# Will this change to a Trainium2 kernel pass its check?

The kernel runs 3 model parts in a row (wavlm, owsm, tinymoe) on the 8 cores of one Trainium2 chip. It is written with Tile and Bass and kept as a source tree under src/, which a build step joins into one file. The check builds it, runs it in the instruction-level simulator with the race detector on, and compares the outputs with a reference. The source before the change passes.

## The change

~~~diff
--- a/src/owsm/gate.py
+++ b/src/owsm/gate.py
@@ -29,6 +29,7 @@
     ctx, nc, flags = work.ctx, work.nc, work.flags
     ut, chan = ctx["o_ut"], ctx["o_chan32"]
     flags.wait(nc.tensor, ("normalised", 1))
+    flags.wait(nc.tensor, ("values", 1))
     for i, side in enumerate(("dve", "act")):
         ps = work.spare[i][:].bitcast(BF16)[:, 0:TOKENS].rearrange("p (t x) -> p t x", t=TT)
         for t in range(TT):
--- a/src/schedule.py
+++ b/src/schedule.py
@@ -69,9 +69,9 @@
     o_attention.queries_keys(ctx)
     w_handover.send(ctx, 1)
     o_attention.attend(ctx, {
-        0: [o_attention.values], 1: [gate.statistics], 2: [gate.normalise], 3: [gate.turn],
-        4: [lambda w: gate.convolve(w, 0)], 5: [lambda w: gate.product(w, 0), lambda w: gate.convolve(w, 1)],
-        6: [lambda w: gate.product(w, 1)]})
+        0: [gate.statistics, o_attention.values], 1: [gate.normalise, gate.turn],
+        2: [lambda w: gate.convolve(w, 0), lambda w: gate.product(w, 0)],
+        3: [lambda w: gate.convolve(w, 1), lambda w: gate.product(w, 1)]})
     gate.send(ctx, 0)
     gate.send(ctx, 1)
     o_attention.send_head(ctx, 0)
~~~

## Review

The diff moves gate.statistics, normalise, turn, convolve and product to earlier hook indices in src/schedule.py and adds a wait on ("values", 1) to a function of src/owsm/gate.py. This read of gate.py from its top asks what each gate function reads, writes, waits for and raises, and which function received the new wait.

~~~text
$ cat -n src/owsm/gate.py | sed -n '1,75p'
1	from src.common.ctx import ALU, BF16, F32
2	from src.common.exchange import GATHER
3	from src.common.matmul import accumulate, affine, transpose
4	from src.owsm.config import EPS, HALF, PAD, TAPS, TOKENS, TT
5	def clear_pads(ctx):
6	    ctx.nc.gpsimd.memset(ctx.new("o_ut")[:], 0.0)
7	    ctx.nc.gpsimd.memset(ctx.new("o_pair")[:], 0.0)
8	def statistics(work):
9	    ctx, nc, flags, small = work.ctx, work.nc, work.flags, work.ctx["o_stats"]
10	    for t in range(TT):
11	        last = nc.vector.bn_aggr(small[:, 2 * t : 2 * t + 2], ctx["o_gsr"][:, :, 6 * t : 6 * t + 6])
12	    r, var = small[:, 8 : 8 + TT], small[:, 1 : 2 * TT : 2]
13	    shifted = nc.gpsimd.tensor_scalar(r, var, 1.0, EPS, ALU.mult, ALU.add)
14	    flags.hold(shifted, flags.set("aggregated", last))
15	    root = nc.gpsimd.tensor_tensor(r, r, ctx["minus_half"][:, 0:TT], ALU.pow)
16	    flags.set("root", flags.hold(root, flags.set("shifted", shifted)))
17	    flags.finish("aggregated", ctx["o_gsr"])
18	    flags.finish("root", ctx["minus_half"])
19	def normalise(work):
20	    ctx, nc, flags, small = work.ctx, work.nc, work.flags, work.ctx["o_stats"]
21	    gn = ctx.new("o_gn")
22	    for t in range(TT):
23	        out = nc.vector.tensor_scalar(gn[:, t, :], ctx["o_gate"][:, t, :], small[:, 2 * t : 2 * t + 1], small[:, 8 + t : 9 + t], ALU.subtract, ALU.mult)
24	        if t == 0:
25	            flags.hold(out, ("root", 1))
26	    flags.set("normalised", out)
27	    flags.finish("normalised", small, ctx["o_gate"])
28	def turn(work):
29	    ctx, nc, flags = work.ctx, work.nc, work.flags
30	    ut, chan = ctx["o_ut"], ctx["o_chan32"]
31	    flags.wait(nc.tensor, ("normalised", 1))
32	    for i, side in enumerate(("dve", "act")):
33	        ps = work.spare[i][:].bitcast(BF16)[:, 0:TOKENS].rearrange("p (t x) -> p t x", t=TT)
34	        for t in range(TT):
35	            last = transpose(nc, ps[:, t, :], ctx["o_gn"][:, t, i:HALF:2], ctx["ident"][:])
36	        turned = flags.set("gate_in", last)
37	        dst = ut[:, i, PAD : PAD + TOKENS].rearrange("p (t x) -> p t x", t=TT)
38	        out = affine(nc, side, dst, ps, chan[:, 0, i : i + 1], chan[:, 1, i : i + 1])
39	        flags.set(f"{side}_gate", flags.hold(out, turned))
40	        flags.finish(f"{side}_gate", chan, ut)
41	    flags.finish("gate_in", ctx["o_gn"], ctx["ident"])
42	def convolve(work, i):
43	    ctx, nc, flags = work.ctx, work.nc, work.flags
44	    flags.wait(nc.tensor, (("dve_gate", "act_gate")[i], 1))
45	    taps = [(ctx["o_diag"][:, i, j, :], ctx["o_ut"][:, i, j : j + TOKENS]) for j in range(TAPS)]
46	    flags.set("conv", accumulate(nc, work.spare[i][:], taps))
47	    flags.finish("conv", ctx["o_diag"], ctx["o_ut"])
48	def product(work, i):
49	    ctx, nc, flags, ps, au = work.ctx, work.nc, work.flags, work.spare[i], work.ctx.new(f"o_au{i}")
50	    flags.set(f"product{i}", flags.hold(nc.vector.tensor_tensor(au[:], ps[:], ctx["o_at"][:, i, :], ALU.mult), ("conv", i + 1)))
51	    flags.finish(f"product{i}", au, ps, ctx["o_at"])
52	def send(ctx, i):
53	    ctx.exchange.send(ctx["o_aur"][:, i, :, :], ctx[f"o_au{i}"][:], GATHER)
~~~

The new wait stands in gate.turn, whose transposes write work.spare[0] and work.spare[1] (lines 32-35); convolve writes work.spare[i] and product reads it and o_at. From the names o_attention.values and attend in the diff, this look at src/owsm/attention.py asks where values writes, what raises "values", and how the hooks are handed on.

~~~text
$ cat -n src/owsm/attention.py | sed -n '1,75p'
1	from src.common.attend import MIX, Attention
2	from src.common.ctx import ALU, BF16, F32
3	from src.common.exchange import GATHER
4	from src.common.matmul import accumulate, affine, transpose
5	from src.owsm.config import HEAD, HEADS, KT, SCALE, TOKENS, TT
6	from src.owsm.constants import B_K, B_Q, B_V
7	def queries_keys(ctx):
8	    nc, h, w, b = ctx.nc, ctx["o_h"], ctx["o_wqkv"], ctx["o_bcols"]
9	    banks = ctx.arena.banks(1, 2)
10	    qps, kps = (banks.take((128, TOKENS), F32, n) for n in "qk")
11	    for i, ps in enumerate((qps, kps)):
12	        accumulate(nc, ps[:], [(w[:, i, k, :], h[:, k, :]) for k in range(KT)])
13	    nc.vector.tensor_scalar(ctx.new("o_qt")[:], qps[:], b[:, B_Q : B_Q + 1], SCALE, ALU.add, ALU.mult)
14	    affine(nc, "act", ctx.new("o_kt")[:], kps[:], bias=b[:, B_K : B_K + 1])
15	    nc.gpsimd.memset(ctx.new("o_v")[:], 1.0)
16	def values(work):
17	    ctx, nc, flags, h, w, v = work.ctx, work.nc, work.flags, work.ctx["o_h"], work.ctx["o_wqkv"], work.ctx["o_v"]
18	    ps = work.spare[0]
19	    for t in range(TT):
20	        mm = accumulate(nc, ps[:, 128 * t : 128 * (t + 1)], [(h[:, k, 128 * t : 128 * (t + 1)], w[:, 2, k, :]) for k in range(KT)])
21	    out = affine(nc, "act", v[:, :, :, 0:HEAD], ps[:].rearrange("p (t h e) -> p t h e", t=TT, e=HEAD))
22	    flags.set("values", flags.hold(out, flags.set("v_in", mm)))
23	    flags.finish("v_in", h, w)
24	    flags.finish("values", v)
25	def tiles(ctx):
26	    mix, rel, v = ctx.new("o_mix"), ctx["o_rel"], ctx["o_v"]
27	    for h in range(HEADS):
28	        rows = slice(HEAD * h, HEAD * (h + 1))
29	        for j in range(TT):
30	            first = 128 * (TT - 1 - j)
31	            yield dict(q=ctx["o_qt"][rows, 128 * j : 128 * (j + 1)], k=ctx["o_kt"][rows, :], bias=rel[:, h, first : first + TOKENS],
32	                       v=[v[:, r, h, :] for r in range(TT)], out=mix[:, j, rows])
33	def turned_view(bank):
34	    return bank[:].bitcast(BF16)[:, 0:TOKENS].rearrange("p (t x) -> p t x", t=TT)
35	def turn_head(work, h):
36	    ctx, nc, flags, rows = work.ctx, work.nc, work.flags, slice(HEAD * h, HEAD * (h + 1))
37	    mixt = ctx.new(f"o_mixt{h}")
38	    ps = turned_view(work.spare[h])
39	    flags.wait(nc.tensor, (f"product{h}", 1))
40	    for i in (TT * h + TT - 2, TT * h + TT - 1):
41	        flags.wait(nc.tensor, work.written[i])
42	    for j in range(TT):
43	        last = transpose(nc, ps[rows, j, :], ctx["o_mix"][:, j, rows], ctx["ident"][:])
44	    turned = flags.set("head", last)
45	    out = affine(nc, "dve", mixt[rows, :], ps[rows].rearrange("p j t -> p (j t)"), bias=ctx["o_bcols"][rows, B_V : B_V + 1])
46	    flags.set(f"head{h}", flags.hold(out, turned))
47	    flags.finish(f"head{h}", mixt, work.spare[h], ctx["o_bcols"])
48	    flags.finish("head", ctx["o_mix"], ctx["ident"])
49	def send_head(ctx, h):
50	    rows = slice(HEAD * h, HEAD * (h + 1))
51	    ctx.exchange.send(ctx["o_mixr"][rows], ctx[f"o_mixt{h}"][rows, :], GATHER)
52	def attend(ctx, gate_steps):
53	    ctx.new("o_stats")
54	    inputs = [ctx[n] for n in ("o_qt", "o_kt", "o_rel", "o_v")]
55	    work = Attention(ctx, "o", list(tiles(ctx)), inputs, ctx["o_mix"], ((0, 1, 2), (3, 4), (5,)),
56	                     "aggregated shifted root normalised gate_in dve_gate act_gate conv product0 product1 head head0 head1")
57	    work.spare = [ctx.arena.bank(b, (128, TOKENS), F32, "spare") for b in (6, 7)]
58	    between = {step: [*more] for step, more in gate_steps.items()}
59	    for h in range(HEADS):
60	        between.setdefault(TT * (h + 1) - 1 + MIX, []).append(lambda w, h=h: turn_head(w, h))
61	    work.run(between)
~~~

values writes spare[0] on the tensor engine, affine "act" reads it and raises "values" (lines 16-24); turn_head reuses spare[h] and waits for product{h} on nc.tensor (line 39); spare is banks 6 and 7 (line 57). From the import in line 1, this look at src/common/attend.py asks where between hooks run among the tiles' instructions, and how flags wait, hold and finish.

~~~text
$ cat -n src/common/attend.py | sed -n '1,80p'
1	from src.common.ctx import BF16, F32
2	from src.common.matmul import accumulate, affine, transpose
3	from src.common.softmax import exp_rows, minus_max
4	from src.common.sync import Flags
5	TURN, MIX = 2, 3
6	SIDES = ("dve", "act")
7	class Attention:
8	    def __init__(self, ctx, name, tiles, inputs, out, banks, more=""):
9	        arena, self.ctx, self.nc, self.work = ctx.arena, ctx, ctx.nc, tiles
10	        self.keys = tiles[0]["k"].shape[-1]
11	        self.kt = self.keys // 128
12	        s, t, o = banks
13	        self.s = [arena.bank(b, (128, self.keys), F32, "s") for b in s]
14	        self.t = [arena.bank(b, (128, self.kt, 128), BF16, "pt") for b in t]
15	        self.o = [arena.bank(b, (128, 65), F32, "o") for b in o]
16	        self.p = [ctx.new(f"{name}_p{i}") for i in range(3)]
17	        self.pt = [ctx.new(f"{name}_pt{i}") for i in range(3)]
18	        self.soft = ctx.new(f"{name}_soft")
19	        self.flags = Flags(ctx, "scored maximum exp turned dve act mixed inverse dve_out act_out v_in values " + more)
20	        self.inputs, self.out, self.copied, self.written = inputs, out, {}, {}
21	    def col(self, c, i):
22	        at = c * len(self.work) + i
23	        return self.soft[:, at : at + 1]
24	    def scores(self, i):
25	        w, s, flags = self.work[i], self.s[i % len(self.s)], self.flags
26	        scored = flags.set("scored", accumulate(self.nc, s[:], [(self.ctx["flip"][:], w["bias"]), (w["q"], w["k"])]))
27	        flags.set("maximum", flags.hold(minus_max(self.nc, self.col(0, i), s[:]), scored))
28	    def exp(self, i):
29	        flags, p = self.flags, self.p[i % 3]
30	        flags.set("exp", flags.hold(exp_rows(self.nc, p[:], self.s[i % len(self.s)][:], self.col(0, i)), ("maximum", i + 1)))
31	    def turn(self, i):
32	        flags, p, ps, pt = self.flags, self.p[i % 3], self.t[i % 2], self.pt[i % 3]
33	        flags.wait(self.nc.tensor, ("exp", i + 1))
34	        for r in range(self.kt):
35	            last = transpose(self.nc, ps[:, r, :], p[:, 128 * r : 128 * (r + 1)], self.ctx["ident"][:])
36	        side, turned = SIDES[i % 2], flags.set("turned", last)
37	        self.copied[i] = flags.set(side, flags.hold(affine(self.nc, side, pt[:], ps[:]), turned))
38	    def mix(self, i):
39	        flags, w, pt, o = self.flags, self.work[i], self.pt[i % 3], self.o[i % len(self.o)]
40	        if i == 0:
41	            flags.wait(self.nc.tensor, ("values", flags.counts["values"]))
42	        flags.wait(self.nc.tensor, self.copied[i])
43	        if i >= len(self.o):
44	            flags.wait(self.nc.tensor, self.written[i - len(self.o)])
45	        mixed = flags.set("mixed", accumulate(self.nc, o[:], [(pt[:, r, :], w["v"][r]) for r in range(self.kt)]))
46	        inverse = flags.set("inverse", flags.hold(self.nc.vector.reciprocal(self.col(1, i), o[:, 64:65]), mixed))
47	        side = SIDES[1 - i % 2]
48	        out = affine(self.nc, side, w["out"], o[:, 0:64], scale=self.col(1, i))
49	        self.written[i] = flags.set(f"{side}_out", flags.hold(out, inverse))
50	    def run(self, between=None):
51	        n, flags, done = len(self.work), self.flags, {}
52	        with self.ctx.tc.tile_critical(name="attend", done=done):
53	            for i in range(n + MIX):
54	                if i < n:
55	                    self.scores(i)
56	                if 0 <= i - TURN < n:
57	                    self.turn(i - TURN)
58	                if 0 <= i - MIX < n:
59	                    self.mix(i - MIX)
60	                if i < n:
61	                    self.exp(i)
62	                for more in (between or {}).get(i, ()):
63	                    more(self)
64	            flags.finish("scored", self.ctx["flip"], *self.inputs)
65	            flags.finish("exp", *self.s)
66	            flags.finish("turned", *self.p)
67	            flags.finish("mixed", self.ctx["ident"], *self.pt, *self.inputs)
68	            for side in SIDES:
69	                flags.finish(side, *self.t)
70	                flags.finish(f"{side}_out", self.out, self.soft, *self.o)
71	            flags.done(done)
~~~

Hooks run after exp(i) inside one tile_critical (lines 52-63), and mix(0), which waits for "values" at line 41, now comes after gate.turn in program order. Hazards named: spare[0] overwritten by gate.turn, flag counts, engine order, SBUF tiles made earlier, inputs of the hooks. From Flags in line 4, what do set, hold, wait, finish and done do in src/common/sync.py?

~~~text
$ cat -n src/common/sync.py | sed -n '1,70p'
1	class Flags:
2	    def __init__(self, ctx, names):
3	        names, pool = names.split(), ctx.semaphores
4	        pool += [ctx.tc.alloc_semaphore(f"flag{i}") for i in range(len(pool), len(names))]
5	        self.sems = dict(zip(names, pool))
6	        self.counts = dict.fromkeys(self.sems, 0)
7	        self.tiles = {n: [] for n in self.sems}
8	    def set(self, name, instruction):
9	        instruction.then_inc(self.sems[name], 1)
10	        self.counts[name] += 1
11	        return name, self.counts[name]
12	    def wait(self, engine, event):
13	        name, value = event
14	        engine.wait_ge(self.sems[name], value)
15	    def hold(self, instruction, event):
16	        name, value = event
17	        instruction.wait_op(self.sems[name], value, "sem-ge")
18	        return instruction
19	    def finish(self, name, *tiles):
20	        self.tiles[name] += [t[:] for t in tiles]
21	    def done(self, into):
22	        for name, sem in self.sems.items():
23	            if self.counts[name]:
24	                into[(sem, self.counts[name])] = self.tiles[name]
~~~

The attention lines did not show where the tiles of the hooks lie in SBUF or who writes o_at, o_gsr, o_gate, o_diag and o_chan32. From the tile names in gate.py, this grep asks for each place in src/ where these tiles, and the tiles o_gn, o_ut, o_au and o_stats, are placed, written or read.

~~~text
$ grep -rnE 'o_(gn|ut|au|aur|stats|gsr|gate|at|diag|chan32|au\{i\}|au0|au1)\b|o_au' src
src/schedule.py:24:EARLY, LATE = "w_all1 o_nr o_gsr o_mixr o_aur".split(), "o_mgr o_n2r o_x2r o_first o_mdr w_all0 o_all t_partr".split()
src/owsm/local_in.py:15:    out, gs = ctx.new("o_gate"), ctx.new("o_gs")
src/owsm/local_in.py:19:    ctx.exchange.send(ctx["o_gsr"][:], gs[:], GATHER)
src/owsm/local_in.py:21:    nc, h, w, at = ctx.nc, ctx["o_h"], ctx["o_win"], ctx.new("o_at")
src/owsm/constants.py:17:    nc.vector.tensor_copy(ctx.new("o_chan32")[:], ctx["o_chan"][:])
src/owsm/constants.py:22:    nc, ident, cols, diag, mdiag = ctx.nc, ctx["ident"], ctx["o_tapcols"], ctx.new("o_diag"), ctx.new("o_mdiag")
src/owsm/gate.py:6:    ctx.nc.gpsimd.memset(ctx.new("o_ut")[:], 0.0)
src/owsm/gate.py:9:    ctx, nc, flags, small = work.ctx, work.nc, work.flags, work.ctx["o_stats"]
src/owsm/gate.py:11:        last = nc.vector.bn_aggr(small[:, 2 * t : 2 * t + 2], ctx["o_gsr"][:, :, 6 * t : 6 * t + 6])
src/owsm/gate.py:17:    flags.finish("aggregated", ctx["o_gsr"])
src/owsm/gate.py:20:    ctx, nc, flags, small = work.ctx, work.nc, work.flags, work.ctx["o_stats"]
src/owsm/gate.py:21:    gn = ctx.new("o_gn")
src/owsm/gate.py:23:        out = nc.vector.tensor_scalar(gn[:, t, :], ctx["o_gate"][:, t, :], small[:, 2 * t : 2 * t + 1], small[:, 8 + t : 9 + t], ALU.subtract, ALU.mult)
src/owsm/gate.py:27:    flags.finish("normalised", small, ctx["o_gate"])
src/owsm/gate.py:30:    ut, chan = ctx["o_ut"], ctx["o_chan32"]
src/owsm/gate.py:35:            last = transpose(nc, ps[:, t, :], ctx["o_gn"][:, t, i:HALF:2], ctx["ident"][:])
src/owsm/gate.py:41:    flags.finish("gate_in", ctx["o_gn"], ctx["ident"])
src/owsm/gate.py:45:    taps = [(ctx["o_diag"][:, i, j, :], ctx["o_ut"][:, i, j : j + TOKENS]) for j in range(TAPS)]
src/owsm/gate.py:47:    flags.finish("conv", ctx["o_diag"], ctx["o_ut"])
src/owsm/gate.py:49:    ctx, nc, flags, ps, au = work.ctx, work.nc, work.flags, work.spare[i], work.ctx.new(f"o_au{i}")
src/owsm/gate.py:50:    flags.set(f"product{i}", flags.hold(nc.vector.tensor_tensor(au[:], ps[:], ctx["o_at"][:, i, :], ALU.mult), ("conv", i + 1)))
src/owsm/gate.py:51:    flags.finish(f"product{i}", au, ps, ctx["o_at"])
src/owsm/gate.py:53:    ctx.exchange.send(ctx["o_aur"][:, i, :, :], ctx[f"o_au{i}"][:], GATHER)
src/owsm/plan.py:21:        Buf("o_chan32", (128, 2, 2), F32, "w_out", "o_attn"),
src/owsm/plan.py:27:        Buf("o_diag", (128, 2, TAPS, 128), BF16, "w_up", "o_attn"),
src/owsm/plan.py:37:        Buf("o_at", (128, 2, TOKENS), BF16, "o_local", "o_attn"),
src/owsm/plan.py:38:        Buf("o_gate", (128, TT, HALF), F32, "o_local", "o_attn"),
src/owsm/plan.py:40:        Buf("o_gsr", (128, 8, 6 * TT), F32, "w_hand", "o_attn"),
src/owsm/plan.py:46:        Buf("o_stats", (128, 16), F32, "o_attn", "o_attn"),
src/owsm/plan.py:51:        Buf("o_gn", (128, TT, HALF), BF16, "o_attn", "o_attn"),
src/owsm/plan.py:52:        Buf("o_ut", (128, 2, TOKENS + 2 * PAD), BF16, "w_hand", "o_attn"),
src/owsm/plan.py:53:        *(Buf(f"o_au{i}", (128, TOKENS), BF16, "o_attn", "o_branch") for i in range(2)),
src/owsm/plan.py:54:        Buf("o_aur", (128, 2, 8, TOKENS), BF16, "w_hand", "o_branch"),
src/owsm/attention.py:53:    ctx.new("o_stats")
src/owsm/branch.py:11:    accumulate(ctx.nc, ps[:], [(ctx["o_wout"][:, r, i, :], ctx["o_aur"][:, i, r, :]) for i in range(2) for r in range(8)])
~~~

Sets raise one semaphore per name by 1, waits stand on the named engine; plan.py lines 21-53 give gate tiles lifetimes by phase, with o_gn and o_au made in o_attn. Open: o_gsr is filled by an exchange (local_in.py line 19) that gate.statistics now reads sooner. From the diff's second file, what does src/schedule.py place before and after attend, and what are EARLY and LATE for?

~~~text
$ cat -n src/schedule.py | sed -n '20,90p'
20	    "w_load w_qkv w_attn w_out w_up w_hand o_local o_qkv o_attn o_branch o_merge o_mid o_mup o_mdown"
21	    " t_norm t_qkv t_attn t_out"
22	).split()
23	ORDERED = {mybir.EngineType.PE, mybir.EngineType.DVE, mybir.EngineType.Activation, mybir.EngineType.Pool}
24	EARLY, LATE = "w_all1 o_nr o_gsr o_mixr o_aur".split(), "o_mgr o_n2r o_x2r o_first o_mdr w_all0 o_all t_partr".split()
25	def bufs():
26	    return [*consts.bufs("w_load", "t_out"), *w_plan.bufs(), *o_plan.bufs(), *t_plan.bufs()]
27	def wavlm(ctx, stream):
28	    w_handover.declare(ctx)
29	    o_handover.declare(ctx)
30	    ctx.exchange.open(["w_mixr"], 1)
31	    w_loads.first(ctx, stream)
32	    w_loads.second(ctx, stream)
33	    o_loads.vectors(ctx, stream)
34	    t_loads.vectors(ctx, stream)
35	    consts.keep_warm(ctx, 7, 12)
36	    project.turn_x(ctx)
37	    consts.keep_warm(ctx, 7, 6)
38	    project.qkv(ctx)
39	    w_attention.attend(ctx, {half: [lambda w, half=half: project.values(w, half)] for half in range(2)})
40	    w_attention.scatter_mix(ctx)
41	    ctx.exchange.close()
42	    ctx.nc.scalar.preload_act_table(ACT.Gelu_apprx_tanh)
43	    z = mixout.begin(ctx)
44	    sent = mixout.widen(ctx)
45	    constants.columns(ctx)
46	    w_loads.third(ctx, stream, sent)
47	    z, chunks = mixout.project(ctx, z)
48	    o_loads.weights(ctx, stream)
49	    consts.keep_warm(ctx, 7, 7)
50	    mixout.first_norm(ctx, z, chunks)
51	    mixout.residual(ctx)
52	    constants.diagonals(ctx)
53	    ffn.second_norm(ctx, 1, ffn.both(ctx, 1, (6, 7), (2, 3)))
54	def owsm(ctx, stream):
55	    ctx.exchange.open(EARLY, 9)
56	    gate.clear_pads(ctx)
57	    constants.own_rows(ctx)
58	    norm_in.normalise_own(ctx)
59	    products = constants.bias_products(ctx)
60	    feed = ffn.up(ctx, 0)
61	    constants.folded_sums(ctx, *products)
62	    constants.folded_gains(ctx)
63	    t_loads.tables(ctx)
64	    norm_in.turn(ctx)
65	    constants.folded_attention_gain(ctx)
66	    t_loads.cache(ctx, stream, "k", ctx.rows_arrived)
67	    local_in.gate(ctx)
68	    local_in.product_half(ctx)
69	    o_attention.queries_keys(ctx)
70	    w_handover.send(ctx, 1)
71	    o_attention.attend(ctx, {
72	        0: [o_attention.values], 1: [gate.statistics], 2: [gate.normalise], 3: [gate.turn],
73	        4: [lambda w: gate.convolve(w, 0)], 5: [lambda w: gate.product(w, 0), lambda w: gate.convolve(w, 1)],
74	        6: [lambda w: gate.product(w, 1)]})
75	    gate.send(ctx, 0)
76	    gate.send(ctx, 1)
77	    o_attention.send_head(ctx, 0)
78	    o_attention.send_head(ctx, 1)
79	    ctx.exchange.close()
80	    output.clear(ctx)
81	    ctx.exchange.open(LATE, 14, "late")
82	    constants.folded_mid_gain(ctx)
83	    branch.local_out(ctx)
84	    merge.convolve(ctx, 1)
85	    consts.keep_warm(ctx, 7, 3)
86	    branch.attention_out(ctx)
87	    merge.convolve(ctx, 0)
88	    merge.project(ctx)
89	    w_handover.store(ctx, 1)
90	    x2 = merge.begin(ctx)
~~~

The grep over src/ showed o_gsr read in gate.py and sent to in local_in.py line 19, but not what delays a reader until the remote data lie there. From the import of GATHER out of src.common.exchange in gate.py line 2, this grep asks which lines of src/common/exchange.py hold a definition or name waits, arrivals, semaphores or tile_critical.

~~~text
$ grep -rnE 'def |wait|arriv|semaphores|tile_critical' src/common/exchange.py
8:    def __init__(self, ctx):
10:    def open(self, names, sends, stream=None):
16:    def close(self):
20:    def send(self, out, in_, pattern):
27:        self.handle.wait_inc(sem, inc, acquire=[out])
28:    def to_root(self, received, pieces):
~~~

schedule.py showed one attend with sends after it (lines 69-78), and EARLY used at line 55; exchange.py line 27 attaches an arrival with acquire=[out]. Open: whether tiles read by a hook inside tile_critical get their waits at entry or per instruction. This grep in lib/concourse asks where tile_critical is defined.

~~~text
$ grep -rnE 'tile_critical|critical.*(wait|clear|depend|sem)|def (tile_critical|_critical|exit_critical|enter_critical)' lib/concourse
(library or docs, not printed)
~~~

The attention lines name banks through ctx.arena.bank with 6 and 7 for spare and 0 to 5 for the other PSUM tiles (attention.py lines 55-57). This grep over src/ asks which other lines take banks by number around attend, so that the tenants ahead of spare[0] and spare[1] are known.

~~~text
$ grep -rnE 'arena\.bank|def banks?\(|def take|def new\(|keep_warm\(|semaphores' src
src/tinymoe/norm.py:10:    ps = ctx.arena.bank(2, (128, KT, SEQS), F32, "xt")
src/tinymoe/norm.py:28:    ps = ctx.arena.bank(5, (SEQS, 1), F32, "ss")
src/tinymoe/norm.py:35:    out = [ctx.arena.bank(3 + n, (SEQS, 512), F32, "x") for n in range(2)]
src/tinymoe/output.py:12:    ps = ctx.arena.bank(0, (96, 512), F32, "part")
src/tinymoe/output.py:19:    ps = ctx.arena.bank(1, (96, 512), F32, "y2")
src/tinymoe/attention.py:7:    s = ctx.arena.bank(1, (ROWS, CACHE), F32, "s")
src/tinymoe/attention.py:8:    own = ctx.arena.bank(5, (ROWS, 1), F32, "own")
src/tinymoe/attention.py:34:    ps, pt = ctx.arena.bank(2, (128, KEYS, ROWS), BF16, "pt"), ctx.new("t_pt")
src/tinymoe/attention.py:38:    vx, vps = ctx.new("t_vx"), ctx.arena.bank(0, (ROWS, HEAD), F32, "vx")
src/tinymoe/attention.py:41:    o = ctx.arena.bank(5, (HEAD, ROWS), F32, "o")
src/tinymoe/qkv.py:5:    ps = ctx.arena.bank(0, (SEQS, QKV), F32, "qkv")
src/tinymoe/qkv.py:26:    ps = ctx.arena.bank(2, (128, GROUP + 1, SEQS), BF16, "qkt")
src/wavlm/project.py:6:    banks = ctx.arena.banks(0, 1, 2, 3)
src/wavlm/project.py:22:    banks = ctx.arena.banks(4, 5, 6, 7)
src/wavlm/project.py:23:    ps = ctx.arena.bank(7, (128, cols.n), BF16, "cols")
src/wavlm/project.py:26:    ps = ctx.arena.bank(6, (HT, 128), BF16, "bup")
src/wavlm/project.py:43:        work.v_bank = ctx.arena.bank(7, (128, 2, SLICE), F32, "v")
src/wavlm/mixout.py:7:    tiles = [ctx.arena.bank(c, (96, TT, 128), BF16, "mixt") for c in range(2)]
src/wavlm/mixout.py:18:    banks = ctx.arena.banks(0, 1, 5, 6)
src/wavlm/mixout.py:27:    z = [ctx.arena.bank(2 + i, (128, CHUNK), F32, "z") for i in range(2)]
src/wavlm/mixout.py:48:    banks = [ctx.arena.bank(b, (128, half, 128), BF16, "x1t") for b in (4, 6)]
src/wavlm/ffn.py:13:        self.banks = [ctx.arena.bank(b, (128, PER_BANK, HALF), F32, "up") for b in UP_BANKS]
src/wavlm/ffn.py:33:        self.rows = [arena.bank(b, (HALF, CHUNK), F32, "z2") for b in row_banks]
src/wavlm/ffn.py:34:        self.zt_banks = [arena.bank(b, (128, DT // 2, HALF), F32, "zt") for b in banks]
src/schedule.py:35:    consts.keep_warm(ctx, 7, 12)
src/schedule.py:37:    consts.keep_warm(ctx, 7, 6)
src/schedule.py:49:    consts.keep_warm(ctx, 7, 7)
src/schedule.py:85:    consts.keep_warm(ctx, 7, 3)
src/schedule.py:99:    cache.turn(ctx, ctx.arena.banks(3, 1), range(0, 8))
src/common/sync.py:3:        names, pool = names.split(), ctx.semaphores
src/common/ctx.py:12:        self.tiles, self.semaphores = {}, []
src/common/ctx.py:13:    def new(self, name):
src/common/arena.py:40:    def take(self, shape, dtype, name):
src/common/arena.py:43:        return self.arena.bank(bank, shape, dtype, name)
src/common/arena.py:62:    def bank(self, bank, shape, dtype, name):
src/common/arena.py:65:    def banks(self, *ids):
src/common/consts.py:46:def keep_warm(ctx, bank, count):
src/common/consts.py:48:    ps = ctx.arena.bank(bank, (128, 512), F32, "warm")
src/common/rowblock.py:10:    ps = [ctx.arena.bank(b, (128, 2, STEPS, 128), BF16, "rows") for b in banks]
src/common/attend.py:13:        self.s = [arena.bank(b, (128, self.keys), F32, "s") for b in s]
(56 lines in all)
~~~

The bank grep showed keep_warm and other takers of banks 6 and 7, all through arena.bank; it did not show what gates a hook at the section's entry. The grep in lib/concourse pointed to tile_rust.pyi line 849 for the definition. This read there asks what waits stand at the entry, what done= means and when flag semaphores are cleared.

~~~text
$ cat -n lib/concourse/tile_rust.pyi | sed -n '846,925p'
(library or docs, not printed)
~~~

The stub gave only the signature of tile_critical with done= as a map from a semaphore and count to access patterns; it did not show the entry waits or the clears. This grep in docs/ asks what the pages say of waits at entry, done= and semaphores of a tile_critical body.

~~~text
$ grep -rnE 'tile_critical|done=' docs
(library or docs, not printed)
~~~

The grep in docs/ pointed to docs/trainium-docs/programming-models/02-tile.md, lines 118 to 160: Tile adds no waits between the instructions of a section's body, done= removes the wait at the entry that is described there, and the values in done= count from the entry. Still open: whether inputs such as o_gsr and banks 6 and 7 are ready for hooks that run sooner. This read asks which waits there are when done= is given.

~~~text
$ cat -n docs/trainium-docs/programming-models/02-tile.md | sed -n '116,166p'
(library or docs, not printed)
~~~

02-tile.md says that with done= Tile makes a body instruction wait for what came earlier on its own tensors, while ordering the body's instructions against each other is left to the kernel. Each pair of overlapping accesses by two engines within the body on spare[0], spare[1], o_stats, o_gn and o_ut is ordered by the kernel's flags. The arrival code of o_gsr and the placement code stayed unread and count as open. Does the changed kernel pass?

## Verdict

1. Change: the gate hooks run at steps 0 to 3 instead of 1 to 6; gate.turn gains a wait on ("values", 1).
2. Weightiest risk: gate.turn overwrites spare[0] while the "act" affine of values (attention.py 21) reads it. Before, mix(0) at step 3 waited for "values" (attend.py 40-41) ahead of the hook. Now turn is at step 1, and its own tensor wait precedes the transposes. Closed.
3. Later uses of the banks: convolve waits for dve_gate or act_gate (gate.py 44), product for conv i+1 (50), turn_head for product{h} (attention.py 39). Closed.
4. o_stats and o_gn: aggregated, shifted, root and normalised chain the accesses (gate.py 14-31). Closed.
5. Counts: values is set once, and conv is set by convolve 0, then 1. Closed.
6. Engine order: every hook's waits name flags set earlier in program order; turn's waits need values of step 0 and normalised of step 1. The reuse of s, p and pt rests on waits in attend.py that do not depend on the hooks. No cycle found.
7. Inputs: 02-tile.md says that with done=, which attend.py 52 passes, Tile makes a body instruction wait for what came earlier on its own tensors; local_in precedes attend in schedule.py 67-71. The arrival code of o_gsr was not read, so this is likely safe.
8. SBUF: plan.py gives o_gn and o_au lifetimes by phase, and the phase is unchanged. The placement code was not read; a new overlap is unlikely.

Forecast: passes.

## The check

~~~text
tile_stack_wavlm_owsm_tinymoe.py: 47 modules, 1713 lines
Relative error of output 0 in the simulator: 3.132e-03
Relative error of output 1 in the simulator: 5.435e-03
Relative error of output 2 in the simulator: 6.024e-03
1 passed
~~~

## What the pass rests on

The changed kernel passed, and the three relative errors printed were at most 6.024e-03. The output does not say why. The safety argument rests on the wait on ("values", 1) in gate.turn, since mix(0) with its own wait now comes later. With that wait alone removed, does the race detector report the transposes of gate.turn against the affine of values on spare[0]?

The wait on ("values", 1) in gate.turn keeps the tensor engine from transposing into spare[0] before the "act" affine of values (attention.py line 21) has read it. The other wait ahead, "normalised", comes from nc.vector after "root" on nc.gpsimd, so it carries no order from the affine; the wait for "exp" and the one in mix(0) come later, at steps 2 and 3. Without the wait, write and read of spare[0] have no order and should give a data race.

~~~diff
--- a/src/owsm/gate.py
+++ b/src/owsm/gate.py
@@ -29,7 +29,6 @@
     ctx, nc, flags = work.ctx, work.nc, work.flags
     ut, chan = ctx["o_ut"], ctx["o_chan32"]
     flags.wait(nc.tensor, ("normalised", 1))
-    flags.wait(nc.tensor, ("values", 1))
     for i, side in enumerate(("dve", "act")):
         ps = work.spare[i][:].bitcast(BF16)[:, 0:TOKENS].rearrange("p (t x) -> p t x", t=TT)
         for t in range(TT):
~~~

Data race: the race detector should raise RaceCondition between the transpose in gate.turn that writes spare[0], bank 6, and the affine of values that reads it (attention.py line 21). The build should still succeed.

~~~text
tile_stack_wavlm_owsm_tinymoe.py: 47 modules, 1712 lines
E   concourse.bass_interp.WorkerRaceCondition: Worker process crashed during simulation: 6 (exit code 1)
E   Worker 6 raised bass_rust.PsumBankConflict: PSUM bank conflict (core 5): PE WRITE(spare_68_2194) and the earlier Activation READ(spare_68_2194) both use PSUM bank 6, partitions 0-31, and nothing orders them: the earlier instruction is Activation instruction #58 and engine PE is only synchronized with Activation instructions through #56. Two engines may not access one 2048-byte PSUM bank within the same 32-partition quadrant at the same time, reads included and whether or not their bytes overlap (here partitions 0-127 on Activation and 0-127 on PE): the bank is one single-ported RAM per partition and the hardware does not arbitrate. On trn2 the NEFF runs to completion and NRT reports TRAINIUM_NC_ERROR_TYPE_PSUM_COLLISION (NRT_EXEC_COMPLETED_WITH_ERR, code 1004), a colliding read can return corrupted data and a colliding Activation or DVE write is mostly dropped; measured for every pairing of a PE write, an Activation read or write and a DVE read or write in one block, clean across quadrants and across banks. Order the two with a semaphore wait, or put them on different banks. (neu
E   Prior Instruction I-2231 : ACT TensorCopy wait:S[flag10]>=3 out=[dt.bfloat16@o_v_1600_set:[[390, 128], [65, 6], [1, 64]]] in=[dt.float32@spare_68_2194_set:[[384, 128], [1, 384]]]  update:S[flag11]++1 layer=timed_kernel
E   Current Instruction I-2241 :  PE Matmult wait:S[DMAHOSTGEN2_88]>=32 out=[dt.bfloat16@spare_68_2194_set:[[768, 128], [1, 128]]] in=[dt.bfloat16@ident_109_set:[[128, 128], [1, 128]], dt.bfloat16@o_gn_2236_set:[[768, 128], [2, 128]]] start_tensor_calc=True stop_tensor_calc=True is_transpose=True tile_size=(128, 128) tile_position=(0, 0)  layer=timed_kernel
E   Prior READ AP: PhysicalAccessPattern(ap=[[384, 128], [1, 384]], offset=0, dtype=dt.float32, dynamic_ap_info=None, memref='spare_68_2194', memsetref='spare_68_2194_set', shape_register=None, bass_ap=None)
E   Current WRITE AP: PhysicalAccessPattern(ap=[[768, 128], [1, 128]], offset=0, dtype=dt.bfloat16, dynamic_ap_info=None, memref='spare_68_2194', memsetref='spare_68_2194_set', shape_register=None, bass_ap=None)
E   Prior Instruction Traceback:
E     File "test_sim_stack_wavlm_owsm_tinymoe.py", line 1161, in test_tile_stack_wavlm_owsm_tinymoe
E       _rtest()
E     File "test_sim_stack_wavlm_owsm_tinymoe.py", line 867, in test_tile_stack_wavlm_owsm_tinymoe
E       _ret = tile_stack_wavlm_owsm_tinymoe_kernel(tc, ins, outs)
E     File "src/main.py:16, in tile_stack_wavlm_owsm_tinymoe_kernel
E       schedule__run(ctx)
E     File "src/schedule.py:126, in schedule__run
E       schedule__tinymoe(ctx, stream, schedule__owsm(ctx, stream))
E     File "src/schedule.py:71, in schedule__owsm
E       owsm_attention__attend(ctx, {
E     File "src/owsm/attention.py:61, in owsm_attention__attend
E       work.run(between)
E     File "src/common/attend.py:63, in run
E       more(self)
E     File "src/owsm/attention.py:21, in owsm_attention__values
E       out = common_matmul__affine(nc, "act", v[:, :, :, 0:owsm_config__HEAD], ps[:].rearrange("p (t h e) -> p t h e", t=owsm_config__TT, e=owsm_config__HEAD))
E     File "src/common/matmul.py:13, in common_matmul__affine
E       return nc.scalar.copy(out, in_)
E   Current Instruction Traceback:
E     File "test_sim_stack_wavlm_owsm_tinymoe.py", line 1161, in test_tile_stack_wavlm_owsm_tinymoe
E       _rtest()
E     File "test_sim_stack_wavlm_owsm_tinymoe.py", line 867, in test_tile_stack_wavlm_owsm_tinymoe
E       _ret = tile_stack_wavlm_owsm_tinymoe_kernel(tc, ins, outs)
E     File "src/main.py:16, in tile_stack_wavlm_owsm_tinymoe_kernel
E       schedule__run(ctx)
E     File "src/schedule.py:126, in schedule__run
E       schedule__tinymoe(ctx, stream, schedule__owsm(ctx, stream))
E     File "src/schedule.py:71, in schedule__owsm
E       owsm_attention__attend(ctx, {
E     File "src/owsm/attention.py:61, in owsm_attention__attend
E       work.run(between)
E     File "src/common/attend.py:63, in run
E       more(self)
E     File "src/owsm/gate.py:35, in owsm_gate__turn
E       last = common_matmul__transpose(nc, ps[:, t, :], ctx["o_gn"][:, t, i:owsm_config__HALF:2], ctx["ident"][:])
E     File "src/common/matmul.py:8, in common_matmul__transpose
E       return nc.tensor.transpose(out, in_, ident)
1 failed
~~~

## Why

In src/owsm/attention.py, `values` has the Activation engine read spare[0] (line 21) and raises "values" from that read. In src/owsm/gate.py, `turn` has the tensor engine write spare[0]. The change moves `turn` from step 3 to step 1, ahead of the wait on "values" in mix(0) (src/common/attend.py, lines 40-41), and gives `turn` its own wait on ("values", 1); this version passed. With that line alone removed, worker 6 raised PsumBankConflict on bank 6 between these two accesses, where the forecast had named RaceCondition. The runs do not isolate the other moved steps.

In both versions that passed, a tensor-engine wait on "values" preceded the transposes of gate.turn into spare[0]; in the version that failed, that wait came only after them.

Read before the verdict: src/owsm/gate.py:1-75, src/owsm/attention.py:1-75, src/common/attend.py:1-80, src/common/sync.py:1-70, src/schedule.py:20-90, lib/concourse/tile_rust.pyi:846-925, docs/trainium-docs/programming-models/02-tile.md:116-166.
